# Will this change to a Trainium2 kernel pass its check?

The kernel runs 3 model parts in a row (retnet, t5enc, opt) on the 8 cores of one Trainium2 chip. It is written with Tile and Bass and kept as a source tree under src/, which a build step joins into one file. The check builds it, runs it in the instruction-level simulator with the race detector on, and compares the outputs with a reference. The source before the change passes.

## The change

~~~diff
--- a/src/common/consts.py
+++ b/src/common/consts.py
@@ -6,6 +6,8 @@
         nc = env.nc
         self.carve = Carve(env.arena, "const")
         square = lambda: self.carve.tile([P, P], BF16)
+        self.filler = env.arena.sbuf("recv0", [P, 512], BF16)
+        nc.vector.memset(self.filler, 1.0)
         self.identity, self.flip, self.mask = square(), square(), square()
         self.mean_model, self.mean_head = square(), square()
         one_where(nc, self.identity, step=-1, base=0)
--- a/src/common/heads.py
+++ b/src/common/heads.py
@@ -1,5 +1,5 @@
 from src.common.columns import Column, columns
-from src.common.kinds import ACT, ALU, BF16, P
+from src.common.kinds import ACT, BF16, P
 HEADS, WIDTH = 4, 64
 PAIRS = HEADS // 2
 class Heads:
@@ -32,8 +32,10 @@
     def query(bank, m):
         for h in (2 * m, 2 * m + 1):
             rows, out = half(h), heads.q[h][half(h), cols]
-            add = 0.0 if bias("q") is None else bias("q")[rows, m : m + 1]
-            nc.vector.tensor_scalar(out, bank[rows, :], add, scale, op0=ALU.add, op1=ALU.mult)
+            if bias("q") is None:
+                nc.scalar.activation(out, bank[rows, :], ACT.Copy, scale=scale)
+            else:
+                nc.scalar.activation(out, bank[rows, :], ACT.Identity, bias=bias("q")[rows, m : m + 1], scale=scale)
     parts = ((w.k, key), (w.v, value), (w.q, query))
     jobs = [Column(panels, m, lambda bank, m=m, f=f: f(bank, m)) for panels, f in parts for m in range(PAIRS)]
     return columns(env, jobs, hidden.natural, hidden.natural_view, chunk, banks, fan, last)
--- a/src/common/mm.py
+++ b/src/common/mm.py
@@ -1,4 +1,4 @@
-from src.common.kinds import ACT, ALU
+from src.common.kinds import ACT, ALU, F32, P
 from src.common.loom import pe_us
 def chain(nc, out, pairs):
     last = len(pairs) - 1
@@ -10,6 +10,10 @@
         nc.tensor.matmul(out, lhsT=weights, rhs=acts, start=i == 0, stop=i == last)
         if i % stride == stride - 1:
             yield pe_us(stride, cols)
+def warm(env, bank, matmuls):
+    out = env.arena.bank(bank, [P, 512], F32)
+    for _ in range(matmuls):
+        env.nc.tensor.matmul(out, lhsT=env.const.identity, rhs=env.const.filler, start=True, stop=True)
 class Evac:
     def __init__(self, nc, pattern="sv"):
         self.nc, self.pattern, self.turn = nc, pattern, 0
--- a/src/common/vectors.py
+++ b/src/common/vectors.py
@@ -1,4 +1,4 @@
-from src.common.kinds import BF16, F32, P
+from src.common.kinds import ALU, BF16, F32, P
 GROUPS = (
     ("retnet_g_a", 1, 16), ("retnet_g_m", 1, 16), ("t5enc_g_a", 1, 16), ("t5enc_g_m", 1, 16),
     (None, 4, 16),
@@ -6,7 +6,8 @@
     ("opt_b_up", 2, 8), ("opt_b_q", 2, 2), ("opt_b_k", 2, 2), ("opt_b_v", 2, 2),
 )
 class Vectors:
-    def __init__(self, env, bank):
+    def __init__(self, env, bank, factors):
+        self.factors = factors
         self.env, self.bank, self.where, row = env, bank, {}, 0
         for name, layers, rows in GROUPS:
             self.where[name] = (row, rows)
@@ -28,6 +29,11 @@
         turned = self.env.arena.bank(self.bank, [P, P], BF16)
         self.env.nc.tensor.transpose(turned, rows_in, self.env.const.identity)
         self.env.nc.vector.tensor_copy(self.cols[:, b * P : (b + 1) * P], turned)
+        for name, factor in self.factors.items():
+            first, rows = self.where[name]
+            if first // P == b:
+                cols = self.cols[:, first : first + 2 * rows]
+                self.env.nc.vector.tensor_scalar(cols, cols, factor, None, op0=ALU.mult)
     def later(self, b):
         rows_in = self.load(b)
         yield 12.0
--- a/src/opt/layer.py
+++ b/src/opt/layer.py
@@ -12,7 +12,8 @@
 class Opt:
     def __init__(self, env, layer, weights, x, bufs):
         self.env, self.layer, self.w, self.x, self.bufs = env, layer, weights, x, bufs
-        self.evac, self.first, self.second = Evac(env.nc), [None, None], [None, None]
+        self.evac, self.first, self.second = Evac(env.nc, "sv"), [None, None], [None, None]
+        self.evac_down = Evac(env.nc, "s")
         self.soft, self.banks = attend.softmax(env, bufs), Banks(env.arena, (0, 1, 2))
     def vec(self, name):
         return self.env.vectors.get(f"opt_{name}", self.layer)
@@ -38,7 +39,7 @@
     def down(self, c):
         self.second[c.index] = b = Boundary(self.env, c, 2)
         acts = [self.bufs.hid[c.index][:, e, :] for e in range(HIDDEN // P)]
-        return partial_sums(self.env, self.w.down, acts, b, self.banks, self.evac, c is CHUNKS[-1])
+        return partial_sums(self.env, self.w.down, acts, b, self.banks, self.evac_down, c is CHUNKS[-1])
     def finish(self, c):
         x, bias = self.x[c.index], self.vec("b_down")
         if self.layer + 1 < LAYERS:
--- a/src/opt/mlp.py
+++ b/src/opt/mlp.py
@@ -1,12 +1,9 @@
 from src.common.columns import Column, columns
-from src.common.kinds import ACT, ALU, P
+from src.common.kinds import ACT, P
 from src.opt.config import HIDDEN
 def up(env, panels, hidden, bias, out, banks, last):
     def relu(bank, m):
-        if m % 2:
-            env.nc.scalar.activation(out[:, m, :], bank, ACT.Relu, bias=bias[:, m : m + 1])
-        else:
-            env.nc.vector.tensor_scalar(out[:, m, :], bank, bias[:, m : m + 1], 0.0, op0=ALU.add, op1=ALU.max)
+        env.nc.scalar.activation(out[:, m, :], bank, ACT.Relu, bias=bias[:, m : m + 1])
     jobs = [Column(panels, m, lambda bank, m=m: relu(bank, m)) for m in range(HIDDEN // P)]
     return columns(env, jobs, hidden.by_owner, hidden.owner_view, hidden.chunk, banks, 3, last)
 
--- a/src/retnet/layer.py
+++ b/src/retnet/layer.py
@@ -14,7 +14,8 @@
 class Retnet:
     def __init__(self, env, weights):
         self.env, self.w, self.bufs = env, weights, Buffers(env)
-        self.evac, self.x = Evac(env.nc), streams(env, CHUNKS)
+        self.evac, self.x = Evac(env.nc, "s"), streams(env, CHUNKS)
+        self.evac_down = Evac(env.nc, "s")
         self.turn, self.tables = Banks(env.arena, (4, 5, 6)), Tables(env, self.bufs)
         self.hidden, self.attention = [None, None], [None, None]
         self.first, self.second = [None, None], [None, None]
@@ -28,7 +29,7 @@
     def scale(self, c, rows):
         ingest.scale(self.env, c, rows)
     def ingest(self, c, rows):
-        self.hidden[c.index] = yield from ingest.normed(self.env, c, rows, self.gain("retnet_g_a"), self.turn, self.evac)
+        self.hidden[c.index] = yield from ingest.normed(self.env, c, rows, self.gain("retnet_g_a"), self.turn, Evac(self.env.nc))
     def project(self, c, part):
         h, banks, last = self.hidden[c.index], self.env.banks, c is CHUNKS[-1]
         if part in ("q", "k"):
@@ -58,7 +59,7 @@
     def down(self, c):
         self.second[c.index] = b = Boundary(self.env, c, 4)
         acts = [self.bufs.hid[c.index][:, e, :] for e in range(VT)]
-        return partial_sums(self.env, self.w.down, acts, b, self.env.banks, self.evac, c is CHUNKS[-1])
+        return partial_sums(self.env, self.w.down, acts, b, self.env.banks, self.evac_down, c is CHUNKS[-1])
     def finish(self, c):
         x, env = self.x[c.index], self.env
         def norms(y):
--- a/src/schedule.py
+++ b/src/schedule.py
@@ -6,12 +6,14 @@
 from src.common.exchange import Exchange
 from src.common.kinds import BF16, CORES, ENGINES, KT, P
 from src.common.loom import Loom, in_turn
+from src.common.mm import warm
 from src.common.outputs import PIECES, PITCH, emit
 from src.common.settle import Turn
 from src.common.stream import Stream
 from src.common.tokens import LONG, SHORT
 from src.common.vectors import Vectors
 from src.opt import plan as opt_plan
+from src.opt.config import SCALE
 from src.opt.layer import Opt
 from src.retnet import plan as retnet_plan
 from src.retnet.layer import Retnet
@@ -36,7 +38,7 @@
     weights = [retnet_plan.Weights(env.ins), t5enc_plan.Weights(env.ins), *(opt_plan.Weights(env.ins, i) for i in range(2))]
     a, b = LONG
     env.const = Consts(env)
-    env.vectors = vectors = Vectors(env, bank=7)
+    env.vectors = vectors = Vectors(env, bank=7, factors={"opt_b_q": SCALE})
     ret = Retnet(env, weights[0])
     env.stream = Stream(env, [x for w in weights for x in w.loads])
     rows = [ret.load_rows(a)]
@@ -45,6 +47,7 @@
     env.stream.pump(1)
     rows.append(ret.load_rows(b))
     env.stream.pump()
+    warm(env, 6, 14)
     ret.scale(a, rows[0])
     vectors.turn(0, gains)
     loom.run(ret.ingest(a, rows[0]))
--- a/src/t5enc/layer.py
+++ b/src/t5enc/layer.py
@@ -14,7 +14,8 @@
 class T5enc:
     def __init__(self, env, weights, x):
         self.env, self.w, self.x, self.bufs = env, weights, x, Buffers(env)
-        self.evac, self.opt_x = Evac(env.nc), [None, None]
+        self.evac, self.opt_x = Evac(env.nc, "sv"), [None, None]
+        self.evac_down = Evac(env.nc, "s")
         self.first, self.second = [None, None], [None, None]
         self.soft = attend.softmax(env, self.bufs)
     def load_bias(self, behind):
@@ -36,7 +37,7 @@
     def down(self, c, banks):
         self.second[c.index] = b = Boundary(self.env, c, 4)
         acts = [self.bufs.hid[c.index][:, e, :] for e in range(HIDDEN // P)]
-        return partial_sums(self.env, self.w.down, acts, b, banks, self.evac, c is CHUNKS[-1])
+        return partial_sums(self.env, self.w.down, acts, b, banks, self.evac_down, c is CHUNKS[-1])
     def finish(self, c):
         return to_layer(self.env, self.second[c.index], self.x[c.index], None, self.opt_norms if c.index == 0 else lambda y: [])
     def opt_norms(self, y):
~~~

## Review

No result has been seen yet. The change adds a filler tile at arena name recv0, a warm loop on bank 6, and a rescaled q bias. Where does src name the recv regions, the const region and the arena's sbuf and bank?

~~~text
$ grep -rnE 'recv0|recv|"const"|def sbuf|def bank' src
src/schedule.py:25:        env.hidden, env.recv = [flat(f"hidden{c}") for c in range(2)], [flat(f"recv{c}") for c in range(2)]
src/schedule.py:28:        receives = [*env.hidden, *env.recv, *(t for pair in env.landing for t in pair)]
src/common/arena.py:6:    ("recv0", 12288),
src/common/arena.py:7:    ("recv1", 12288),
src/common/arena.py:13:    ("const", 4352),
src/common/arena.py:24:    def sbuf(self, region, shape, dtype, at=0):
src/common/arena.py:31:    def bank(self, index, shape, dtype):
src/common/consts.py:7:        self.carve = Carve(env.arena, "const")
src/common/boundary.py:19:        whole, step = chunk.buffer(env.recv), CORES * self.size
src/common/boundary.py:20:        self.recv = [whole[:, g * step : (g + 1) * step].rearrange("p (r f) -> p r f", r=CORES) for g in range(groups)]
src/common/boundary.py:26:        self.counts[g] = self.env.exchange.scatter(self.recv[g], tile.rearrange("p s i t -> p s (i t)"), self.slots[g])
src/common/boundary.py:40:        add, own, recv = self.adder.tensor_tensor, self.chunk.own, self.recv[g]
src/common/boundary.py:41:        self.env.exchange.arrived(self.slots[g], self.counts[g], recv)
src/common/boundary.py:44:        add(two[:, 0:4, :], recv[:, 0:4, :], recv[:, 4:8, :], ALU.add)
~~~

The grep showed recv0 with a size of 12288 in src/common/arena.py and env.recv made in src/schedule.py line 25. The filler tile is carved from recv0 directly. How does arena.sbuf place a tile, and do two tiles of one region collide or share a slot?

~~~text
$ cat -n src/common/arena.py | sed -n '1,80p'
1	from src.common.kinds import P, size_of
2	REGIONS = (
3	    ("ring", 65536),
4	    ("hidden0", 12288),
5	    ("hidden1", 12288),
6	    ("recv0", 12288),
7	    ("recv1", 12288),
8	    ("send", 15360),
9	    ("resid", 6144),
10	    ("norm", 19520),
11	    ("act", 30720),
12	    ("att", 21504),
13	    ("const", 4352),
14	)
15	BANK = 2048
16	class Arena:
17	    def __init__(self, sbuf, psum):
18	        self.pools, self.at, self.count = (sbuf, psum), {}, 0
19	        base = 0
20	        for name, size in REGIONS:
21	            self.at[name] = (base, size)
22	            base += size
23	        self.total = base
24	    def sbuf(self, region, shape, dtype, at=0):
25	        base, size = self.at[region]
26	        need = size_of(dtype)
27	        for n in shape[1:]:
28	            need *= n
29	        assert at + need <= size, (region, shape, at, need, size)
30	        return self._tile(self.pools[0], shape, dtype, base + at)
31	    def bank(self, index, shape, dtype):
32	        return self._tile(self.pools[1], shape, dtype, index * BANK)
33	    def _tile(self, pool, shape, dtype, offset):
34	        assert shape[0] <= P
35	        self.count += 1
36	        name = f"t{self.count}"
37	        return pool.tile(list(shape), dtype, name=name, tag=name, bufs=1, offset=offset)
38	class Carve:
39	    def __init__(self, arena, region, at=0):
40	        self.arena, self.region, self.at = arena, region, at
41	    def tile(self, shape, dtype):
42	        t = self.arena.sbuf(self.region, shape, dtype, self.at)
43	        need = size_of(dtype)
44	        for n in shape[1:]:
45	            need *= n
46	        self.at += -(-need // 32) * 32
47	        return t
48	class Banks:
49	    def __init__(self, arena, indices):
50	        self.arena, self.indices, self.turn = arena, indices, 0
51	    def take(self, shape, dtype):
52	        self.turn += 1
53	        return self.arena.bank(self.indices[(self.turn - 1) % len(self.indices)], shape, dtype)
~~~

The first grep named src/schedule.py lines 25 and 28 as the place where the recv tiles are made and listed as receives. In what order are these, the Exchange and the Consts issued there?

~~~text
$ cat -n src/schedule.py | sed -n '1,80p'
1	from contextlib import ExitStack
2	from src.common.arena import Arena, Banks
3	from src.common.boundary import SendRing
4	from src.common.consts import Consts
5	from src.common.env import Env
6	from src.common.exchange import Exchange
7	from src.common.kinds import BF16, CORES, ENGINES, KT, P
8	from src.common.loom import Loom, in_turn
9	from src.common.outputs import PIECES, PITCH, emit
10	from src.common.settle import Turn
11	from src.common.stream import Stream
12	from src.common.tokens import LONG, SHORT
13	from src.common.vectors import Vectors
14	from src.opt import plan as opt_plan
15	from src.opt.layer import Opt
16	from src.retnet import plan as retnet_plan
17	from src.retnet.layer import Retnet
18	from src.t5enc import plan as t5enc_plan
19	from src.t5enc.layer import T5enc
20	def run(tc, ins, outs):
21	    with ExitStack() as stack:
22	        arena = Arena(stack.enter_context(tc.sbuf_pool(name="arena", bufs=1)), stack.enter_context(tc.psum_pool(name="banks", bufs=1)))
23	        env = Env(tc, ins, outs, arena)
24	        flat = lambda name: arena.sbuf(name, [P, CORES * KT * 48], BF16)
25	        env.hidden, env.recv = [flat(f"hidden{c}") for c in range(2)], [flat(f"recv{c}") for c in range(2)]
26	        chunks = (LONG, LONG, SHORT)
27	        env.landing = [[env.nc.dram_tensor(f"rows{i}_{c.index}", [c.width, PIECES, PITCH], BF16)[:, :, :] for c in chunks[i]] for i in range(3)]
28	        receives = [*env.hidden, *env.recv, *(t for pair in env.landing for t in pair)]
29	        env.exchange = stack.enter_context(Exchange(tc, receives, slots=92))
30	        stack.enter_context(tc.manual_schedule(engines=ENGINES))
31	        env.loom, env.turn, env.sends = Loom(), Turn(), SendRing(arena)
32	        env.banks = Banks(arena, (0, 1, 2, 3))
33	        program(env)
34	def program(env):
35	    loom = env.loom
36	    weights = [retnet_plan.Weights(env.ins), t5enc_plan.Weights(env.ins), *(opt_plan.Weights(env.ins, i) for i in range(2))]
37	    a, b = LONG
38	    env.const = Consts(env)
39	    env.vectors = vectors = Vectors(env, bank=7)
40	    ret = Retnet(env, weights[0])
41	    env.stream = Stream(env, [x for w in weights for x in w.loads])
42	    rows = [ret.load_rows(a)]
43	    gains = vectors.load(0)
44	    ret.tables.load()
45	    env.stream.pump(1)
46	    rows.append(ret.load_rows(b))
47	    env.stream.pump()
48	    ret.scale(a, rows[0])
49	    vectors.turn(0, gains)
50	    loom.run(ret.ingest(a, rows[0]))
51	    ret.tables.rotation(ret.turn)
52	    ret.tables.decay()
53	    ret.scale(b, rows[1])
54	    loom.run(ret.project(a, "q"), ret.project(a, "k"))
55	    loom.braid((ret.project(a, "v"), 24), (ret.ingest(b, rows[1]), 16))
56	    env.pid = env.nc.gpsimd.partition_id()
57	    loom.spawn(ret.own_stream())
58	    loom.run(ret.scores(a), ret.mix(a))
59	    norm = loom.spawn(ret.head_norm(a))
60	    loom.run(ret.project(a, "gate"), ret.project(b, "q"))
61	    loom.join(norm)
62	    ret.finish_mix(a)
63	    loom.run(ret.project(b, "k"), ret.project_out(a))
64	    to_a = loom.spawn(ret.settle(a))
65	    for i in (1, 2):
66	        loom.spawn(vectors.later(i))
67	    loom.run(ret.project(b, "v"), ret.scores(b), ret.mix(b))
68	    norm = loom.spawn(ret.head_norm(b))
69	    loom.run(ret.project(b, "gate"))
70	    loom.join(norm)
71	    ret.finish_mix(b)
72	    loom.run(ret.project_out(b))
73	    to_b = loom.spawn(ret.settle(b))
74	    loom.run(ret.up(a, loom.join(to_a)), ret.down(a))
75	    done_a = loom.spawn(ret.finish(a))
76	    loom.run(ret.up(b, loom.join(to_b)), ret.down(b))
77	    done_b = loom.spawn(ret.finish(b))
78	    t5enc_then_opt(env, weights[1:], ret.x, done_a, done_b)
79	def t5enc_then_opt(env, weights, x, done_a, done_b):
80	    loom = env.loom
~~~

arena.py lines 24-37 place each tile at base plus offset, and schedule.py lines 25-29 make the recv tiles before Consts at line 38, so the filler lands on bytes of env.recv[0], made earlier. Hazards named: peers' scatters landing on recv0 while warm matmuls read it; the old recv tile displaced by the filler; the scaled bias columns. How does Exchange send and guard the receive memory?

~~~text
$ cat -n src/common/exchange.py | sed -n '1,80p'
1	from concourse.replica_groups import get_cc_xor_peer_info
2	from src.common.kinds import CORES, ENGINE
3	GROUPS = [list(range(CORES))]
4	ARMS = 256
5	class Exchange:
6	    def __init__(self, tc, receives, slots):
7	        self.tc = tc
8	        self.handle = tc.collective(replica_groups=GROUPS, shared_outs=receives, sems=slots)
9	        self.cc, self.used = None, 0
10	    def __enter__(self):
11	        self.cc = self.handle.__enter__()
12	        return self
13	    def __exit__(self, *error):
14	        return self.handle.__exit__(*error)
15	    def slot(self):
16	        self.used += 1
17	        return self.cc.sems[self.used - 1]
18	    def scatter(self, out, src, slot):
19	        return self.cc.remote_dma_broadcast_einops(out, src, remote_sem=slot, rearrange="R p S f -> S p R f")
20	    def gather(self, out, src, slot):
21	        return self.cc.remote_dma_broadcast_einops(out, src, remote_sem=slot, repeat="R p f -> S p R f")
22	    def to_root(self, parts):
23	        count = 0
24	        for arm in self.tc.SwitchCoreId([ENGINE.Pool], n=ARMS):
25	            rank = arm.logical % CORES
26	            root = get_cc_xor_peer_info(arm.logical, rank, node_id_4=arm.node_id_4) if rank else None
27	            if rank and int(arm) < CORES:
28	                count += root.peer_dma_mask.bit_count()
29	            for out, src, slot in parts:
30	                if rank:
31	                    to = dict(pid=root.peer_pid, routing_id=root.peer_routing_id, dma_engine_mask=root.peer_dma_mask)
32	                    self.cc.remote_dma(out(rank), src, remote_sem=slot, **to)
33	                else:
34	                    self.tc.nc.gpsimd.dma_start(out=out(0), in_=src)
35	        return count
36	    def arrived(self, slot, count, out):
37	        self.cc.wait_inc(slot, count, acquire=[out])
~~~

The arena and schedule lines showed the overlap of filler and recv0, and boundary.py lines 19-44 use env.recv in scatter and add. Which accesses of recv does boundary.py make, and on which engines and in what order?

~~~text
$ cat -n src/common/boundary.py | sed -n '1,80p'
1	from src.common.kinds import ALU, BF16, CORES, F32, KT, P
2	SEND_BYTES = 15360
3	FLIGHT_US, ADD_US, SLOW_ADD_US = 6.5, 1.6, 3.6
4	class SendRing:
5	    def __init__(self, arena):
6	        self.arena, self.at = arena, 0
7	    def take(self, per, own):
8	        need = CORES * per * own * 2
9	        if self.at + need > SEND_BYTES:
10	            self.at = 0
11	        tile = self.arena.sbuf("send", [P, CORES, per, own], BF16, self.at)
12	        self.at += need
13	        return tile
14	class Boundary:
15	    def __init__(self, env, chunk, groups, slack=False):
16	        self.adder, self.add_us = (env.nc.gpsimd, SLOW_ADD_US) if slack else (env.nc.vector, ADD_US)
17	        self.env, self.chunk, self.groups, self.per = env, chunk, groups, KT // groups
18	        self.size = self.per * chunk.own
19	        whole, step = chunk.buffer(env.recv), CORES * self.size
20	        self.recv = [whole[:, g * step : (g + 1) * step].rearrange("p (r f) -> p r f", r=CORES) for g in range(groups)]
21	        self.slots = [env.exchange.slot() for _ in range(groups)]
22	        self.counts, self.sent = [0] * groups, [None] * groups
23	    def buffer(self):
24	        return self.env.sends.take(self.per, self.chunk.own)
25	    def send(self, g, tile):
26	        self.counts[g] = self.env.exchange.scatter(self.recv[g], tile.rearrange("p s i t -> p s (i t)"), self.slots[g])
27	        self.sent[g] = self.env.loom.clock
28	    def rows(self, g):
29	        return slice(g * self.per, (g + 1) * self.per)
30	    def add_to(self, x, bias, after):
31	        for g in range(self.groups):
32	            while self.sent[g] is None:
33	                yield 0.2
34	            yield max(0.0, self.sent[g] + FLIGHT_US - self.env.loom.clock)
35	            self.add_group(g, x, bias)
36	            if after:
37	                after(self.rows(g))
38	            yield self.add_us
39	    def add_group(self, g, x, bias):
40	        add, own, recv = self.adder.tensor_tensor, self.chunk.own, self.recv[g]
41	        self.env.exchange.arrived(self.slots[g], self.counts[g], recv)
42	        two = self.env.arena.sbuf("norm", [P, 6, self.size], BF16, 0)
43	        one = self.env.arena.sbuf("norm", [P, self.size], F32, 12 * self.size)
44	        add(two[:, 0:4, :], recv[:, 0:4, :], recv[:, 4:8, :], ALU.add)
45	        add(two[:, 4:6, :], two[:, 0:2, :], two[:, 2:4, :], ALU.add)
46	        add(one, two[:, 4, :], two[:, 5, :], ALU.add)
47	        mine = x[:, self.rows(g), :]
48	        add(mine, mine, one.rearrange("p (k t) -> p k t", t=own), ALU.add)
49	        if bias is not None:
50	            cols = bias[:, self.rows(g)].unsqueeze(2).broadcast_to([P, self.per, own])
51	            add(mine, mine, cols, ALU.add)
~~~

The schedule lines showed vectors.load(0), turn(0) and later(1), later(2). Which rows and columns does vectors.py place for each group, and which columns would the new factor loop scale?

~~~text
$ cat -n src/common/vectors.py | sed -n '1,60p'
1	from src.common.kinds import BF16, F32, P
2	GROUPS = (
3	    ("retnet_g_a", 1, 16), ("retnet_g_m", 1, 16), ("t5enc_g_a", 1, 16), ("t5enc_g_m", 1, 16),
4	    (None, 4, 16),
5	    ("opt_g_a", 2, 16), ("opt_b_a", 2, 16), ("opt_g_m", 2, 16), ("opt_b_m", 2, 16), ("opt_b_o", 2, 16), ("opt_b_down", 2, 16),
6	    ("opt_b_up", 2, 8), ("opt_b_q", 2, 2), ("opt_b_k", 2, 2), ("opt_b_v", 2, 2),
7	)
8	class Vectors:
9	    def __init__(self, env, bank):
10	        self.env, self.bank, self.where, row = env, bank, {}, 0
11	        for name, layers, rows in GROUPS:
12	            self.where[name] = (row, rows)
13	            row += layers * rows
14	        self.blocks = -(-row // P)
15	        self.cols = env.const.carve.tile([P, self.blocks * P], F32)
16	    def load(self, b):
17	        nc, env = self.env.nc, self.env
18	        rows_in = env.const.carve.tile([P, P], BF16)
19	        nc.vector.memset(rows_in, 0.0)
20	        for name, layers, rows in GROUPS:
21	            first = self.where[name][0] - b * P
22	            if name and 0 <= first < P:
23	                src = env.ins[name]
24	                src = src.rearrange("l (m p) -> (l m) p", p=P) if layers > 1 else src.rearrange("(m p) -> m p", p=P)
25	                nc.scalar.dma_start(out=rows_in[first : first + layers * rows, :], in_=src)
26	        return rows_in
27	    def turn(self, b, rows_in):
28	        turned = self.env.arena.bank(self.bank, [P, P], BF16)
29	        self.env.nc.tensor.transpose(turned, rows_in, self.env.const.identity)
30	        self.env.nc.vector.tensor_copy(self.cols[:, b * P : (b + 1) * P], turned)
31	    def later(self, b):
32	        rows_in = self.load(b)
33	        yield 12.0
34	        self.turn(b, rows_in)
35	    def get(self, name, layer=0):
36	        first, rows = self.where[name]
37	        return self.cols[:, first + layer * rows : first + (layer + 1) * rows]
~~~

vectors.py places opt_b_q at row 336, that is 128 plus six groups of 32 plus 16, with 4 rows, so the scaled columns 336 to 340 fall in block 2 and touch nothing else. exchange.py and boundary.py hand waiting for peers to the library's collective. Where does tile code define that collective, and what does it say of an entry barrier and of shared_outs?

~~~text
$ grep -rnE 'def collective|entry barrier|entry handshake|shared_outs' lib/concourse/tile.py
(library or docs, not printed)
~~~

The grep in lib/concourse/tile.py pointed to line 2266 for tc.collective and to line 2429 as building shared_aps. Does the entry signal depend on the shared tiles only as they stand at entry?

~~~text
$ cat -n lib/concourse/tile.py | sed -n '2425,2504p'
(library or docs, not printed)
~~~

The tile.py lines showed the entry signal as the release of the shared receive tiles when the collective is made, which is before Consts. The arena places every tile with an offset and bufs=1. Which docs lines speak of a tile placed by offset over a live one?

~~~text
$ grep -rnE 'pool\.tile\(.*offset|`offset`|offset=[A-Za-z0-9]+\)|use.after.release|used after|already released|overlapp?ing.*(tile|placed)|kept alive|last use' docs
(library or docs, not printed)
~~~

The docs grep pointed to trainium-docs/programming-models/02-tile.md lines 48-56 for tiles placed by offset, where overlap is allowed and waits are added by first write. What happens there when an earlier tile is used after a later overlapping tile has been written?

~~~text
$ cat -n docs/trainium-docs/programming-models/02-tile.md | sed -n '46,80p'
(library or docs, not printed)
~~~

02-tile.md line 48 says that the first write of a tile placed by offset waits for the last use of tiles written earlier on its bytes. Which lines of tile.py say whether a release is a write or a read of a tile?

~~~text
$ grep -rnE 'release=|``release|releas(e|es|ed|ing) .*(write|read|tile|AP)|uninitiali[sz]ed|unwritten' lib/concourse/tile.py
(library or docs, not printed)
~~~

The tile.py grep pointed to lines 1226-1243, where release and release_for_reading are explained. What does a signal with release order on the sending core?

~~~text
$ cat -n lib/concourse/tile.py | sed -n '1222,1300p'
(library or docs, not printed)
~~~

tile.py lines 1232-1234 say of remote_sem_update that a signal follows the core's earlier reads and writes of its release buffers, save that of a send with its local_sem it follows only the issue. The entry signal's release is likely ordered as a write would be. Does the check stop on the cycle between recv0 and the filler, as those lines suggest?

## Verdict

1. The change puts const.filler in region recv0 at offset 0 (arena.py 24-30). env.recv[0] has 12288 bytes from the same offset (schedule.py 24-25); the filler takes 512 x 2 = 1024.
2. Exchange opens at schedule.py 29, Consts follow at 38. tile.py 2480-2487 gives the release of shared_aps to the first entry signal on gpsimd, unless the group is an HBM pair, which these 8 cores are not. So recv0 is likely held as written from there on.
3. recv0 is used later, in boundary.py 26 and 41-44. If recv0 is held as written, 02-tile.md 48 makes the filler's first write, a vector memset, wait for the last use of recv0. Those adds, except where slack picks gpsimd (boundary.py 16), stand later on the same vector engine under manual_schedule, and the PE warm waits for the memset: a cycle.
4. Open: if the release is not held as a write, the peers' scatters, freed by the entry signal, would race with the filler. This weighs less.
5. opt_b_q is at row 336 with 4 rows, block 2, so the factor loop touches nothing else; (x+b)s equals xs+bs.
6. Result: the build likely finds a deadlock.

Forecast: deadlock.

## The check

~~~text
tile_stack_retnet_t5enc_opt.py: 44 modules, 1456 lines
E   concourse.bass_interp.DeadlockException: Deadlock detected!
E   Tile t5_109 (needed by I-110, InstMemset from src/common/consts.py:10) is waiting for a slot of tag 't5' (without tag= or offset=, a tile's tag is its name) of pool 'arena' (bufs=1); live tiles on the bytes of that tag's free slots: t3_102.
E   Tile t146_901 (needed by I-9120, InstRemoteWaitInc from src/common/stream.py:52) is waiting for a slot of tag 't146' (without tag= or offset=, a tile's tag is its name) of pool 'arena' (bufs=1); live tiles on the bytes of that tag's free slots: t38_166.
E   If tiles on the same bytes must be live at the same time, give one of them other bytes, for example with offset= or a larger ring window.
Core 0 deadlocked waiting for tile slot t5_109 (space=SB, bytes=131072, tag=Some("t5_arena_95")) in I-110
Core 0 deadlocked waiting for tile slot t146_901 (space=SB, bytes=1048576, tag=Some("t146_arena_95")) in I-9120
(cores stuck: [0]; every core's waits and its program are in check.log)
1 failed
~~~

## Finding the cause

The run answered yes: the memset of the filler, t5, waits for t3, which is live, and a second wait names stream.py line 52. What does the stream do at that line, and does it depend on the engines that the first wait stops?

~~~text
$ cat -n src/common/stream.py | sed -n '1,70p'
1	from src.common.arena import REGIONS
2	from src.common.kinds import BF16, P
3	RING_BYTES = dict(REGIONS)["ring"]
4	LANES = 3
5	DONE = 16
6	class Load:
7	    def __init__(self, src, cols):
8	        self.src, self.cols = src, cols
9	        self.k, self.width = src.shape[0] // P, cols.stop - cols.start
10	        self.nbytes = self.k * self.width * 2
11	        self.tile, self.at, self.freed = None, None, False
12	    def view(self):
13	        return self.src[:, self.cols].rearrange("(k p) c -> p k c", p=P)
14	class Panels:
15	    def __init__(self, src, width):
16	        self.width = width
17	        self.loads = [Load(src, slice(c, min(c + width, src.shape[1]))) for c in range(0, src.shape[1], width)]
18	    def column(self, k, m):
19	        i, c = divmod(m * P, self.width)
20	        return self.loads[i].tile[:, k, c : c + P]
21	    def last_of(self, m):
22	        i, c = divmod((m + 1) * P, self.width)
23	        if c == 0:
24	            return self.loads[i - 1]
25	        end = self.loads[-1].cols
26	        return self.loads[-1] if (m + 1) * P == end.stop else None
27	class Stream:
28	    def __init__(self, env, loads):
29	        self.env, self.waiting, self.live, self.head, self.count = env, list(loads), [], 0, 0
30	        self.lanes = [env.tc.alloc_semaphore(f"weights{i}") for i in range(LANES)]
31	    def room(self, need):
32	        if not self.live:
33	            return 0
34	        tail = self.live[0].at
35	        if self.head > tail:
36	            if self.head + need <= RING_BYTES:
37	                return self.head
38	            return 0 if need <= tail else None
39	        return self.head if self.head + need <= tail else None
40	    def pump(self, most=None):
41	        while self.waiting and most != 0 and (at := self.room(self.waiting[0].nbytes)) is not None:
42	            most = None if most is None else most - 1
43	            load = self.waiting.pop(0)
44	            load.at, self.head = at, at + load.nbytes
45	            load.tile = self.env.arena.sbuf("ring", [P, load.k, load.width], BF16, at)
46	            self.issue(load.tile, (load.tile, load.view()))
47	            self.live.append(load)
48	    def issue(self, tile, *parts, behind=None):
49	        nc, lane = self.env.nc, self.lanes[self.count % LANES]
50	        self.count += 1
51	        tiles = [tile] if behind is None else [tile, behind]
52	        with self.env.tc.tile_critical(name="weights", done={(lane, DONE * len(parts)): tiles}):
53	            if behind is not None:
54	                nc.sync.keepalive_nop([nc.sync.lower_ap(behind)])
55	            for out, src in parts:
56	                nc.sync.dma_start(out=out, in_=src).then_inc(lane, DONE)
57	    def free(self, load):
58	        load.freed = True
59	        while self.live and self.live[0].freed:
60	            self.live.pop(0)
61	        self.pump()
62	    def used(self, panels, m, last):
63	        if last and (load := panels.last_of(m)):
64	            self.free(load)
~~~

The output named tiles t3, t5, t38 and t146 in two waits. Which lines of check.log name the instructions that hold or wait for them?

~~~text
$ grep -rnE 't3_102|t5_109|t38_166|t146_901|I-110|I-9120' check.log
2:Core 0, ins I-157, InstMemset from src/common/vectors.py:20 deadlocked waiting for instruction I-110, InstMemset from src/common/consts.py:10 to start in instruction I-157
10:Core 0, ins I-243, InstMatmult from src/common/mm.py:16 deadlocked waiting for instruction I-110, InstMemset from src/common/consts.py:10 to complete in instruction I-243
11:Core 0, ins I-244, InstMatmult from src/common/mm.py:16 deadlocked waiting for instruction I-110, InstMemset from src/common/consts.py:10 to complete in instruction I-244
13:Core 0, ins I-245, InstMatmult from src/common/mm.py:16 deadlocked waiting for instruction I-110, InstMemset from src/common/consts.py:10 to complete in instruction I-245
15:Core 0, ins I-246, InstMatmult from src/common/mm.py:16 deadlocked waiting for instruction I-110, InstMemset from src/common/consts.py:10 to complete in instruction I-246
17:Core 0, ins I-247, InstMatmult from src/common/mm.py:16 deadlocked waiting for instruction I-110, InstMemset from src/common/consts.py:10 to complete in instruction I-247
19:Core 0, ins I-248, InstMatmult from src/common/mm.py:16 deadlocked waiting for instruction I-110, InstMemset from src/common/consts.py:10 to complete in instruction I-248
21:Core 0, ins I-249, InstMatmult from src/common/mm.py:16 deadlocked waiting for instruction I-110, InstMemset from src/common/consts.py:10 to complete in instruction I-249
23:Core 0, ins I-250, InstMatmult from src/common/mm.py:16 deadlocked waiting for instruction I-110, InstMemset from src/common/consts.py:10 to complete in instruction I-250
25:Core 0, ins I-251, InstMatmult from src/common/mm.py:16 deadlocked waiting for instruction I-110, InstMemset from src/common/consts.py:10 to complete in instruction I-251
27:Core 0, ins I-252, InstMatmult from src/common/mm.py:16 deadlocked waiting for instruction I-110, InstMemset from src/common/consts.py:10 to complete in instruction I-252
29:Core 0, ins I-253, InstMatmult from src/common/mm.py:16 deadlocked waiting for instruction I-110, InstMemset from src/common/consts.py:10 to complete in instruction I-253
31:Core 0, ins I-254, InstMatmult from src/common/mm.py:16 deadlocked waiting for instruction I-110, InstMemset from src/common/consts.py:10 to complete in instruction I-254
33:Core 0, ins I-255, InstMatmult from src/common/mm.py:16 deadlocked waiting for instruction I-110, InstMemset from src/common/consts.py:10 to complete in instruction I-255
35:Core 0, ins I-256, InstMatmult from src/common/mm.py:16 deadlocked waiting for instruction I-110, InstMemset from src/common/consts.py:10 to complete in instruction I-256
1786:Core 0, ins I-9121, InstNoOp from src/common/stream.py:52 deadlocked waiting for instruction I-9120, InstRemoteWaitInc from src/common/stream.py:52 to start in instruction I-9121
1787:Core 0, ins I-903, BassTileCriticalSection from src/common/stream.py:52 deadlocked waiting for instruction I-9120, InstRemoteWaitInc from src/common/stream.py:52 to start in instruction I-903
[cut]
~~~

How high in the norm region do the tiles of norm.py reach?

~~~text
$ cat -n src/common/norm.py | sed -n '1,50p'
1	from src.common.kinds import ACT, ALU, BF16, F32, KT, P
2	from src.common.mm import chain
3	from src.common.rsqrt import rsqrt
4	SQ, SCALED, OUT, SCALE = 4096, 5632, 8704, 11776
5	class Norm:
6	    def __init__(self, env, x, own, gain, bias, eps, bank):
7	        self.env, self.x, self.own, self.gain, self.bias, self.eps, self.bank = env, x, own, gain, bias, eps, bank
8	        self.narrow = self.tile([P, KT, own], BF16, SQ)
9	        self.wide = self.tile([P, KT, own], F32, SCALED)
10	    def tile(self, shape, dtype, at):
11	        return self.env.arena.sbuf("norm", shape, dtype, at)
12	    def column(self, col, rows=slice(0, KT)):
13	        return col[:, rows].unsqueeze(2).broadcast_to([P, rows.stop - rows.start, self.own])
14	    def row(self, row, count=KT):
15	        return row.unsqueeze(1).broadcast_to([P, count, self.own])
16	    def halves(self):
17	        half, at = KT // 2, OUT + self.env.turn.count % 2 * 1536
18	        for h in range(2):
19	            yield slice(h * half, (h + 1) * half), self.tile([P, half, self.own], BF16, at + h * 768)
20	        self.env.turn.count += 1
21	    def average(self):
22	        mean = self.env.arena.bank(self.bank, [P, self.own], F32)
23	        chain(self.env.nc, mean, [(self.env.const.mean_model, self.narrow[:, k, :]) for k in range(KT)])
24	        return mean
25	    def scale_of(self, mean):
26	        v, scratch, out = (self.tile([P, self.own], F32, SCALE + i * 192) for i in range(3))
27	        self.env.nc.vector.tensor_scalar(v, mean, self.eps, None, op0=ALU.add)
28	        rsqrt(self.env.nc, out, v, scratch)
29	        return out
30	class Rms(Norm):
31	    def group(self, rows):
32	        nc = self.env.nc
33	        nc.scalar.activation(self.narrow[:, rows, :], self.x[:, rows, :], ACT.Square)
34	        nc.vector.tensor_tensor(self.wide[:, rows, :], self.x[:, rows, :], self.column(self.gain, rows), ALU.mult)
35	    def finish(self):
36	        yield 1.2
37	        scale = self.scale_of(self.average())
38	        return self.scaled(scale)
39	    def scaled(self, scale):
40	        for rows, out in self.halves():
41	            self.env.nc.vector.tensor_tensor(out, self.wide[:, rows, :], self.row(scale, KT // 2), ALU.mult)
42	            yield out
43	class LayerNorm(Norm):
44	    def group(self, rows):
45	        self.env.nc.scalar.activation(self.narrow[:, rows, :], self.x[:, rows, :], ACT.Copy)
46	    def finish(self):
47	        nc = self.env.nc
48	        yield 1.0
49	        nc.vector.tensor_tensor(self.wide, self.x, self.row(self.average()), ALU.subtract)
50	        nc.scalar.activation(self.narrow, self.wide, ACT.Square)
~~~

outputs.py line 7 places rows in norm at ROWS, a value not yet read. Which offset is that?

~~~text
$ cat -n src/common/outputs.py | sed -n '1,30p'
1	from src.common.kinds import BF16, CORES, KT, MODEL, P
2	ROWS = 15424
3	LANDING_US = 12.0
4	PIECES, PITCH = 4, 544
5	def emit(env, index, chunk, y, bank):
6	    nc, own = env.nc, chunk.own
7	    rows = env.arena.sbuf("norm", [own, MODEL], BF16, ROWS)
8	    half = KT // 2
9	    for h in range(2):
10	        turned = env.arena.bank(bank, [own, half, P], BF16)
11	        for k in range(half):
12	            nc.tensor.transpose(turned[:, k, :], y[:, h * half + k, :], env.const.identity)
13	        cols = slice(h * half * P, (h + 1) * half * P)
14	        nc.vector.tensor_copy(rows[:, cols], turned.rearrange("t k p -> t (k p)"))
15	        yield 1.5
16	    landing, slot = env.landing[index][chunk.index], env.exchange.slot()
17	    place = landing[:, :, : MODEL // PIECES].rearrange("(j r t) q f -> r j t q f", r=CORES, j=chunk.tiles)
18	    count = env.exchange.to_root([(lambda rank: place[rank], rows, slot)])
19	    env.loom.spawn(store(env, index, chunk, landing, slot, count))
20	    yield LANDING_US
21	def store(env, index, chunk, landing, slot, count):
22	    yield LANDING_US
23	    with env.tc.If(env.pid == 0):
24	        env.exchange.arrived(slot, count, landing)
25	        env.nc.gpsimd.dma_start(out=env.outs[index][chunk.cols, :].rearrange("t (q f) -> t q f", q=PIECES), in_=landing[:, :, : MODEL // PIECES])
~~~

norm could hold the filler until the warm loop. Which places in src name the norm region?

~~~text
$ grep -rnE '"norm"|'"'"'norm'"'"'|"resid"|region' src
src/retnet/ingest.py:12:        region, at = ROWS_AT[chunk.index]
src/retnet/ingest.py:13:        rows.append(env.arena.sbuf(region, [P, MODEL], BF16, at + j * 4096))
src/retnet/ingest.py:18:    stat = arena.sbuf("norm", [P, 4, count], F32, chunk.index * 64)
src/retnet/ingest.py:20:        junk, total = arena.sbuf("norm", [P, MODEL], BF16, 1024 + j % 2 * 4096), stat[:, 0, j : j + 1]
src/retnet/ingest.py:41:    rows = arena.sbuf("norm", [chunk.own, MODEL], BF16, 9216)
src/common/norm.py:11:        return self.env.arena.sbuf("norm", shape, dtype, at)
src/common/outputs.py:7:    rows = env.arena.sbuf("norm", [own, MODEL], BF16, ROWS)
src/common/arena.py:9:    ("resid", 6144),
src/common/arena.py:10:    ("norm", 19520),
src/common/arena.py:24:    def sbuf(self, region, shape, dtype, at=0):
src/common/arena.py:25:        base, size = self.at[region]
src/common/arena.py:29:        assert at + need <= size, (region, shape, at, need, size)
src/common/arena.py:39:    def __init__(self, arena, region, at=0):
src/common/arena.py:40:        self.arena, self.region, self.at = arena, region, at
src/common/arena.py:42:        t = self.arena.sbuf(self.region, shape, dtype, self.at)
src/common/boundary.py:42:        two = self.env.arena.sbuf("norm", [P, 6, self.size], BF16, 0)
src/common/boundary.py:43:        one = self.env.arena.sbuf("norm", [P, self.size], F32, 12 * self.size)
src/common/residual.py:4:    return [env.arena.sbuf("resid", [P, KT, c.own], F32, c.index * 3072) for c in chunks]
src/common/residual.py:6:    y = env.arena.sbuf("norm", [P, KT, chunk.own], BF16, ROUNDED + 1536 * chunk.index)
src/t5enc/layer.py:46:            x = self.opt_x[s.index] = env.arena.sbuf("resid", [P, KT, s.own], F32, s.index * 2048)
~~~

norm.py, outputs.py and the grep show the norm region of 19520 bytes first used in the run by ret.scale, after the warm loop; check.log shows mm.py line 16 waiting for the memset of consts.py line 10. Does the filler in norm at 15424, clear of the junk rows ending at 9216, cure the cycle?

The message names t5, the filler written by the memset at consts.py line 10, waiting because t3, likely env.recv[0], is live on its bytes. The change placed the filler in recv0 at offset 0, where schedule.py line 25 had already put env.recv[0]. Exchange opens at line 29 and its entry signal releases the receive tiles, before Consts. From then recv0 is likely held until its last use, in the boundary adds, which without slack run on the vector engine behind that memset. The memset therefore waits for work that cannot start before it. check.log shows the next vector memset, vectors.py line 20, waiting for it to start, and the warm matmuls at mm.py line 16 for it to complete. The ring wait on t146 at stream.py line 52 is likely a consequence, as its panels are freed by later matmuls.

~~~diff
--- a/src/common/consts.py
+++ b/src/common/consts.py
@@ -6,7 +6,7 @@
         nc = env.nc
         self.carve = Carve(env.arena, "const")
         square = lambda: self.carve.tile([P, P], BF16)
-        self.filler = env.arena.sbuf("recv0", [P, 512], BF16)
+        self.filler = env.arena.sbuf("norm", [P, 512], BF16, 15424)
         nc.vector.memset(self.filler, 1.0)
         self.identity, self.flip, self.mask = square(), square(), square()
         self.mean_model, self.mean_head = square(), square()
~~~

The build likely finds no cycle, since the filler in norm is written and read before the tiles that later use those bytes. The warm loop stays, and the check likely passes on all 8 cores with the outputs matching the reference.

~~~text
tile_stack_retnet_t5enc_opt.py: 44 modules, 1456 lines
Relative error of output 0 in the simulator: 5.472e-03
Relative error of output 1 in the simulator: 7.207e-03
Relative error of output 2 in the simulator: 8.827e-03
1 passed
~~~

## Why

The change put const.filler in region recv0 at offset 0, on the bytes of env.recv[0], which schedule.py creates and hands to Exchange before Consts. The build stopped in Tile's scheduler: t5, needed by the memset at consts.py line 10, waited for live tile t3, which by arena.py's numbering is env.recv[0]. The boundary adds that read the receive tiles come later, without slack on the same vector engine. The runs do not isolate which access made t3 live; the entry signal's release is the likely one, and the t146 wait is likely a consequence. Moving only the filler to norm at 15424 passed. In these runs, the build failed with a second tile on the bytes of env.recv[0], written after Exchange opened and before the boundary adds, and the check passed where no second tile lay there.

Read before the verdict: src/common/arena.py:1-80, src/schedule.py:1-80, src/common/exchange.py:1-80, src/common/boundary.py:1-80, src/common/vectors.py:1-60, lib/concourse/tile.py:2425-2504, docs/trainium-docs/programming-models/02-tile.md:46-80, lib/concourse/tile.py:1222-1300.
